# Will this change to a Trainium2 kernel pass its check?

The kernel runs 3 model parts in a row (stable3, qwenmoe, mobilellm) on the 8 cores of one Trainium2 chip. It is written with Tile and Bass and kept as a source tree under src/, which a build step joins into one file. The check builds it, runs it in the instruction-level simulator with the race detector on, and compares the outputs with a reference. The source before the change passes.

## The change

~~~diff
--- a/src/common/consts.py
+++ b/src/common/consts.py
@@ -1,7 +1,7 @@
 import ml_dtypes
 import numpy as np
 from src.common.norms import EPS
-from src.common.types import CORES
+from src.common.types import BF16, CORES, F32
 OWN = 12
 def tables():
     p = np.arange(128)
@@ -11,6 +11,14 @@
 def picks():
     t, i, core = np.arange(8 * OWN)[None, :, None], np.arange(OWN)[None, None, :], np.arange(CORES)[:, None, None]
     return t == OWN * (core // 2) + i
+def buffers(a, extra):
+    a.add("consts", (128, sum(t.shape[1] for t in (tables() | extra).values())), BF16, "start", "end")
+    a.add("picks", (8 * OWN, OWN), BF16, "start", "end")
+    a.add("ones", (128, 128), BF16, "start", "end")
+    a.add("ones32", (128, 128), F32, "start", "q_gate_up")
+    a.add("one", (128, 1), F32, "start", "end")
+    a.add("eps", (128, 1), F32, "start", "end")
+    a.bank("warm_ps", (128, 512), F32, 3)
 class Consts:
     def __init__(self, k, extra):
         self.k, self.at = k, {}
--- a/src/common/exchange.py
+++ b/src/common/exchange.py
@@ -1,6 +1,6 @@
 from src.common.types import EVERY_CORE
 class Exchange:
-    def __init__(self, k, out, stream=None):
+    def __init__(self, k, out, stream):
         self.k, self.out = k, out
         self.block = k.tc.collective(replica_groups=EVERY_CORE, shared_outs=[out], sems=1, stream=stream)
         self.cc = self.block.__enter__()
--- a/src/common/gains.py
+++ b/src/common/gains.py
@@ -1,4 +1,4 @@
-from src.common.types import BF16
+from src.common.types import BF16, F32
 VECTORS = [("stable3_g_m", 20, 5), ("stable3_b_m", 20, 5), ("qwenmoe_g_m", 16, 16), ("mobilellm_g_a", 9, 3), ("mobilellm_g_m", 9, 3)]
 COLUMNS = sum(n for _, n, _ in VECTORS)
 def load(k):
@@ -21,6 +21,8 @@
         at += n
     raise KeyError(name)
 def buffers(a):
+    a.add("gains", (128, COLUMNS), F32, "s_norm", "end")
+    a.bank("gains_ps", (128, COLUMNS), F32, 5)
     for name, n, step in VECTORS:
         a.add(f"raw_{name}", (n // step, 128 * step), BF16, "start", "s_norm")
 
--- a/src/mobilellm/finish.py
+++ b/src/mobilellm/finish.py
@@ -5,7 +5,7 @@
     parts = k.buf("m_parts")
     exchange.send(k.buf("m_part")[:], lambda r: parts[:, r, :, :])
 def run(k):
-    keep_warm(k, 5)
+    keep_warm(k, 2)
     with Section(k, "m_finish") as s:
         nc, own, parts, yT, y = k.nc, k.buf("m_part"), k.buf("m_parts"), k.buf("m_yT"), k.buf("m_y")
         ps = k.bank("m_y_ps")
--- a/src/mobilellm/mlp.py
+++ b/src/mobilellm/mlp.py
@@ -6,12 +6,12 @@
 from src.common.types import ACT
 from src.common.views import steps
 from src.mobilellm.config import BATCH, FC, HALVES, K, SEQS, STEP, WIDTH
-def run(k):
+def run(k, meanwhile):
     with Section(k, "m_mlp", banks=(2, 3, 4, 5, 6, 7)) as s:
         x = [k.bank(f"m_x3_ps{i}") for i, (lo, hi) in enumerate(HALVES)]
         summed = add_pairs(k, s, x)
         h_done, sq_done = norm(k, s, x, summed)
-        down(k, s, products(k, s, h_done, sq_done))
+        down(k, s, products(k, s, h_done, sq_done, meanwhile))
 def add_pairs(k, s, x):
     zs, done = k.buf("m_zs"), []
     for ps, (lo, hi) in zip(x, HALVES):
@@ -33,7 +33,7 @@
     for ps, (lo, hi) in zip(x, HALVES):
         s.mark("act", nc.scalar.copy(x3[:, lo:hi, :], ps[:]))
     return h_done, sq_done
-def products(k, s, h_done, sq_done):
+def products(k, s, h_done, sq_done, meanwhile):
     nc, h, t, r, sq = k.nc, k.buf("m_h"), k.buf("m_t"), k.buf("m_r3"), k.buf("m_sq3")
     ss, ready = k.bank("m_ss3_ps"), {}
     ps = {name: k.bank(f"m_{name}_ps") for name, bank in (("gate", 7), ("up", 4))}
@@ -47,6 +47,7 @@
                 total = s.mark("pe", accumulate(k, ss[:], [(k.const.ones[:], sq[:, j, :]) for j in range(K)]))
         ready[name] = s.mark("pe", mm)
         s.free(w, ready[name])
+    meanwhile(s)
     s.wait("dve", total)
     s.wait("dve", inverse_root_by_steps(k, s, r[:, 0, :], ss[:], WIDTH, r[:, 1, :], r[:, 2, :]))
     factor = r[:, 0, :].unsqueeze(1).to_broadcast([128, FC, BATCH])
--- a/src/mobilellm/plan.py
+++ b/src/mobilellm/plan.py
@@ -79,6 +79,6 @@
     views = (lambda t: t[0:E, 0:GROUP, :], lambda t: t[E : 2 * E, 0:GROUP, :], lambda t: t[0:E, GROUP:, :])
     return [Load("m_wo", (128, CHUNKS, WIDTH), BF16, [(view, w[h]) for h, view in enumerate(views)])]
 SHAPES = {"gate": (128, K, HIDDEN), "up": (128, K, HIDDEN), "down": (128, FC, WIDTH)}
-def mlp(k, names):
-    return [Load(f"m_w{n}", SHAPES[n], BF16, [(by_step, rows(k, f"w_{n}"))]) for n in names]
+def mlp(k):
+    return [Load(f"m_w{n}", SHAPES[n], BF16, [(by_step, rows(k, f"w_{n}"))]) for n in SHAPES]
 
--- a/src/schedule.py
+++ b/src/schedule.py
@@ -18,29 +18,20 @@
 import src.stable3.norm as s_norm
 import src.stable3.plan as s_plan
 from src.common.arena import Arena
-from src.common.consts import Consts
 from src.common.exchange import Spread
-from src.common import gains, norms
+from src.common import consts, gains, norms
 from src.common.kernel import Kernel
 from src.common.stream import Stream
 from src.common.to_first import Gather
-from src.common.types import BF16, ENGINE, F32
+from src.common.types import ENGINE
 STAGES = ["start", "s_norm", "s_gate_up", "s_down", "s_hand", "q_norm", "q_gate_up", "q_down", "q_hand", "m_attn", "m_out", "m_mlp", "m_finish", "end"]
 RING = 136 * 1024
 LIMIT = 207 * 1024
 ORDERED = {ENGINE.PE, ENGINE.Activation, ENGINE.DVE, ENGINE.Pool, ENGINE.SP}
 def plan():
     a = Arena(STAGES, RING, LIMIT)
-    a.add("consts", (128, 128 + 12 + 128 + 512 + 12 + 256), BF16, "start", "end")
-    a.add("picks", (96, 12), BF16, "start", "end")
-    a.add("ones32", (128, 128), F32, "start", "q_gate_up")
-    a.add("one", (128, 1), F32, "start", "end")
-    a.add("eps", (128, 1), F32, "start", "end")
+    consts.buffers(a, m_tables.tables())
     gains.buffers(a)
-    a.bank("gains_ps", (128, gains.COLUMNS), F32, 5)
-    a.bank("warm_ps", (128, 512), F32, 3)
-    a.add("gains", (128, gains.COLUMNS), F32, "s_norm", "end")
-    a.add("ones", (128, 128), BF16, "start", "end")
     s_plan.buffers(a)
     q_plan.buffers(a)
     m_plan.buffers(a)
@@ -50,69 +41,67 @@
     k = Kernel(tc, ins, outs, plan())
     with tc.tile_pool(name="sbuf", bufs=1) as k.sbuf, tc.psum_pool(name="psum", bufs=1) as k.psum, tc.manual_schedule(engines=ORDERED):
         k.stream = Stream(k, 0, RING)
-        load = k.stream.load
-        s_norm.load(k)
-        k.pid = k.nc.gpsimd.partition_id()
-        gains.load(k)
-        k.const = Consts(k, m_tables.tables())
-        load(s_plan.gate_up(k))
-        q_enter.load(k)
-        s_hand.load(k)
-        m_enter.load(k)
-        parts = Spread(k, k.buf("s_recv")[0:96, :])
-        norms.use_roots(k)
-        s_norm.run(k)
-        gains.run(k)
-        s_norm.transpose(k)
-        q_enter.gates(k)
-        s_gate_up.run(k)
-        norms.use_roots(k)
-        load(s_plan.down(k))
-        s_down.run(k)
-        s_hand.scatter(k, parts)
-        rows = Spread(k, k.buf("q_y0")[:], stream="second")
-        load(m_plan.cache(k, "k"))
-        load(q_plan.gate_up(k, 0) + q_plan.gate_up(k, 1))
-        s_hand.spread(k, rows)
-        m_cache.run(k)
-        parts = Spread(k, k.buf("q_recv")[:])
-        m_enter.rotation(k)
-        q_norm.run(k)
-        q_gate_up.run(k, 0)
-        q_gate_up.run(k, 1)
-        for x in (2, 3):
-            load(q_plan.gate_up(k, x))
-            q_gate_up.run(k, x)
-        load(q_plan.down(k, "down", 0, 1152))
-        norms.use_roots(k)
-        q_down.first(k)
-        load(m_plan.qk(k))
-        q_hand.send(k, parts)
-        halves = Spread(k, k.buf("m_zs")[:], stream="second")
-        m_enter.clear(k)
-        load(m_plan.cache(k, "v"))
-        load(m_plan.v(k))
-        load(m_plan.out(k))
-        q_down.Rest(k, 0).run()
-        q_down.Rest(k, 1).run()
-        third = q_down.Rest(k, 2)
-        m_attention.run(k, q_hand.hand_over(k, m_config.STEP), third.products)
-        load(m_plan.mlp(k, ("gate", "up")))
-        load(q_plan.down(k, "late", 1152, 2048))
-        load(m_plan.mlp(k, ("down",)))
-        s_hand.store(k, k.buf("q_y0"))
-        m_attention.send(k, halves)
-        rest = Spread(k, k.buf("q_recv2")[:], stream="rows")
-        third.copy_out()
-        q_down.Rest(k, 3).run()
-        q_down.Rest(k, 4).run()
-        q_hand.scatter_rows(k, rest)
-        last = Gather(k, k.buf("m_parts")[:])
-        m_mlp.run(k)
-        m_finish.send(k, last)
-        rest = Gather(k, k.buf("q_y1")[:], stream="rows")
-        q_hand.rows(k)
-        q_hand.send_rows(k, rest)
-        m_finish.run(k)
-        q_hand.store(k)
+        begin(k)
+        stable3(k)
+        parts = qwenmoe(k)
+        mobilellm(k, parts)
+def begin(k):
+    s_norm.load(k)
+    k.pid = k.nc.gpsimd.partition_id()
+    gains.load(k)
+    k.const = consts.Consts(k, m_tables.tables())
+    k.stream.load(s_plan.gate_up(k))
+    q_enter.load(k)
+    s_hand.load(k)
+    m_enter.load(k)
+def stable3(k):
+    sums = Spread(k, k.buf("s_recv")[0:96, :], "sums")
+    norms.use_roots(k)
+    s_norm.run(k)
+    gains.run(k)
+    s_norm.transpose(k)
+    q_enter.gates(k)
+    s_gate_up.run(k)
+    norms.use_roots(k)
+    k.stream.load(s_plan.down(k))
+    s_down.run(k)
+    s_hand.scatter(k, sums)
+    rows = Spread(k, k.buf("q_y0")[:], "rows")
+    k.stream.load(m_plan.cache(k, "k") + q_plan.gate_up(k, 0) + q_plan.gate_up(k, 1))
+    s_hand.spread(k, rows)
+    m_cache.run(k)
+    m_enter.rotation(k)
+def qwenmoe(k):
+    sums = Spread(k, k.buf("q_recv")[:], "sums")
+    q_norm.run(k)
+    for x in range(4):
+        k.stream.load(q_plan.gate_up(k, x) if x > 1 else [])
+        q_gate_up.run(k, x)
+    k.stream.load(q_plan.down(k, "down", 0, 1152))
+    norms.use_roots(k)
+    q_down.first(k)
+    k.stream.load(m_plan.qk(k))
+    q_hand.send(k, sums)
+    return [q_down.Rest(k, n) for n in range(5)]
+def mobilellm(k, rest):
+    halves = Spread(k, k.buf("m_zs")[:], "rows")
+    m_enter.clear(k)
+    k.stream.load(m_plan.cache(k, "v") + m_plan.v(k) + m_plan.out(k))
+    rest[0].run()
+    rest[1].run()
+    m_attention.run(k, q_hand.hand_over(k, m_config.STEP), rest[2].products)
+    k.stream.load(q_plan.down(k, "late", 1152, 2048) + m_plan.mlp(k))
+    s_hand.store(k, k.buf("q_y0"))
+    m_attention.send(k, halves)
+    parts = Gather(k, k.buf("m_parts")[:], "sums")
+    rest[2].copy_out()
+    rest[3].run()
+    m_mlp.run(k, rest[4].products)
+    m_finish.send(k, parts)
+    rest[4].copy_out()
+    q_hand.scatter_rows(k, Spread(k, k.buf("q_recv2")[:], "output"))
+    q_hand.rows(k)
+    q_hand.send_rows(k, Gather(k, k.buf("q_y1")[:], "output"))
+    m_finish.run(k)
+    q_hand.store(k)
 
~~~

## Review

The diff builds five q_down.Rest objects early and passes rest[4].products into m_mlp.run, whose Section names banks 2 to 7. Which banks and byte ranges do the plan files declare, with which stages from and to?

~~~text
$ grep -rnE 'a\.bank\(|a\.add\(|def bank|def add' src
src/qwenmoe/plan.py:6:    a.add("q_gates16", (TOKENS, EXPERTS), BF16, "start", "s_gate_up")
src/qwenmoe/plan.py:7:    a.add("q_gates", (128, EXPERTS, TOKENS), F32, "s_norm", "q_gate_up")
src/qwenmoe/plan.py:8:    a.add("q_y0", (TOKENS, 2560), BF16, "s_hand", "end")
src/qwenmoe/plan.py:9:    a.add("q_sq", (TOKENS, WIDTH), BF16, "q_norm", "q_gate_up")
src/qwenmoe/plan.py:10:    a.add("q_stat", (TOKENS, 4), F32, "q_norm", "q_gate_up")
src/qwenmoe/plan.py:11:    a.add("q_diagonal", (TOKENS, TOKENS), F32, "q_norm", "q_gate_up")
src/qwenmoe/plan.py:12:    a.add("q_r", (128, BLOCKS, TOKENS), F32, "q_norm", "q_gate_up")
src/qwenmoe/plan.py:15:        a.add(f"q_gate{i}", (128, len(PARTS), TOKENS), F32, "q_gate_up", "q_gate_up")
src/qwenmoe/plan.py:16:        a.add(f"q_sg{i}", (128, len(PARTS), TOKENS), F32, "q_gate_up", "q_gate_up")
src/qwenmoe/plan.py:17:        a.add(f"q_up{i}", (128, len(PARTS), TOKENS), F32, "q_gate_up", "q_gate_up")
src/qwenmoe/plan.py:18:    a.add("q_hidT", (128, len(CHUNKS), TOKENS), BF16, "q_gate_up", "m_out")
src/qwenmoe/plan.py:19:    a.add("q_twice", (128, len(CHUNKS), TOKENS), BF16, "q_gate_up", "q_down")
src/qwenmoe/plan.py:20:    a.add("q_part", (TOKENS, PASS_ON), BF16, "q_down", "q_hand")
src/qwenmoe/plan.py:21:    a.add("q_recv", (TOKENS, PASS_ON), BF16, "start", "q_hand")
src/qwenmoe/plan.py:22:    a.add("q_rest", (TOKENS, WIDTH), BF16, "q_hand", "m_finish")
src/qwenmoe/plan.py:23:    a.add("q_recv2", (TOKENS, WIDTH), BF16, "m_out", "m_finish")
src/qwenmoe/plan.py:24:    a.add("q_own", (OWN, WIDTH), BF16, "m_out", "end")
src/qwenmoe/plan.py:25:    a.add("q_y1", (TOKENS, WIDTH), BF16, "q_hand", "end")
src/qwenmoe/plan.py:26:    a.bank("q_r_ps", (128, TOKENS), F32, 4)
src/qwenmoe/plan.py:27:    a.bank("q_gates_ps", (128, EXPERTS, TOKENS), F32, 5)
src/qwenmoe/plan.py:29:        a.bank(f"q_{name}_ps", (128, len(PARTS), TOKENS), F32, i, 2 + i, i, 2 + i)
src/qwenmoe/plan.py:30:    a.bank("q_first_ps", (TOKENS, BANK), F32, 5, 6, 7)
src/qwenmoe/plan.py:32:        a.bank(f"q_rest_ps{n}", (TOKENS, span[3]), F32, bank)
src/qwenmoe/plan.py:33:    a.bank("q_sum_ps", (128, PASS_ON // 128, 12), F32, 0)
src/qwenmoe/plan.py:34:    a.bank("q_row_ps", (OWN, 512), F32, 0, 1, 0, 1, 0)
src/stable3/plan.py:6:    a.add("s_x", (TOKENS, WIDTH), BF16, "start", "s_norm")
src/stable3/plan.py:7:    a.add("s_c", (TOKENS, WIDTH), BF16, "s_norm", "s_norm")
src/stable3/plan.py:8:    a.add("s_stats", (TOKENS, 5, 6), F32, "s_norm", "s_norm")
src/stable3/plan.py:9:    a.add("s_mean", (TOKENS, 2), F32, "s_norm", "s_norm")
src/stable3/plan.py:10:    a.add("s_root", (TOKENS, 2), F32, "s_norm", "s_norm")
src/stable3/plan.py:12:    a.add("s_sg", (128, len(CHUNKS), TOKENS), F32, "s_gate_up", "s_gate_up")
src/stable3/plan.py:13:    a.add("s_hidT", (128, len(CHUNKS), TOKENS), BF16, "s_gate_up", "s_down")
src/stable3/plan.py:14:    a.add("s_part", (TOKENS, WIDTH), BF16, "s_down", "s_hand")
src/stable3/plan.py:15:    a.add("s_recv", (128, WIDTH), BF16, "start", "s_hand")
src/stable3/plan.py:16:    a.add("s_own", (128, SPLIT), BF16, "s_hand", "end")
src/stable3/plan.py:18:        a.bank(f"s_{name}_ps", (128, 5, TOKENS), F32, 2 * i, 2 * i + 1)
src/stable3/plan.py:19:    a.bank("s_down_ps", (TOKENS, BANK), F32, 3, 4, 5, 6, 7)
src/stable3/plan.py:20:    a.bank("s_row_ps", (128, SPLIT // PIECES), F32, 0, 1, 2, 3)
src/mobilellm/mlp.py:15:def add_pairs(k, s, x):
src/mobilellm/plan.py:5:    a.add("m_angle16", (1, 2, 128), BF16, "start", "s_hand")
(108 lines in all)
~~~

The grep listed declarations: q_hidT runs from q_gate_up to m_out (src/qwenmoe/plan.py:18), q_rest_ps banks come from a variable at line 32, and the listing stopped at 40 of 108. The diff moves rest[4].products into m_mlp. What do Rest.products and copy_out read, write and wait on?

~~~text
$ cat -n src/qwenmoe/down.py | sed -n '1,70p'
1	from src.common.section import Section
2	from src.qwenmoe.config import BANK, CHUNKS, PARTS, PASS_ON, SPANS
3	LAST = len(CHUNKS) - 1
4	def rows(c):
5	    return PARTS[CHUNKS[c][1]][1]
6	def weights(k, name, c):
7	    return k.stream["q_{}{}_{}".format(name, *CHUNKS[c])]
8	def first(k):
9	    with Section(k, "q_first") as s:
10	        twice, part = k.buf("q_twice"), k.buf("q_part")
11	        banks = [k.bank(f"q_first_ps{n}") for n in range(PASS_ON // BANK)]
12	        ready = []
13	        for c in range(LAST + 1):
14	            w = weights(k, "down", c)
15	            for n, ps in enumerate(banks):
16	                mm = k.nc.tensor.matmul(ps[:], twice[0 : rows(c), c, :], w[:, n * BANK : (n + 1) * BANK], start=c == 0, stop=c == LAST)
17	                ready += [s.mark("pe", mm)] if c == LAST else []
18	        for n, ps in enumerate(banks):
19	            lane = ("dve", "act")[n % 2]
20	            s.wait(lane, ready[n])
21	            s.mark(lane, k.evac(part[:, n * BANK : (n + 1) * BANK], ps[:], lane))
22	class Rest:
23	    def __init__(self, k, n):
24	        self.k, self.n = k, n
25	        self.name, self.at, self.to, self.width = SPANS[n]
26	        self.lane, self.tile = ("dve", "act")[n % 2], None
27	    def products(self, s):
28	        k, hidT = self.k, self.k.buf("q_hidT")
29	        self.tile = k.bank(f"q_rest_ps{self.n}")
30	        for c in range(LAST + 1):
31	            w = weights(k, self.name, c)[:, self.at : self.at + self.width]
32	            mm = k.nc.tensor.matmul(self.tile[:], hidT[0 : rows(c), c, :], w, start=c == 0, stop=c == LAST)
33	        return s.mark("pe", mm)
34	    def out(self, s, *marks):
35	        s.wait(self.lane, *marks)
36	        s.mark(self.lane, self.k.evac(self.k.buf("q_rest")[:, self.to : self.to + self.width], self.k.touch(self.tile)[:], self.lane))
37	    def run(self):
38	        with Section(self.k, f"q_rest{self.n}") as s:
39	            self.out(s, self.products(s))
40	    def copy_out(self):
41	        with Section(self.k, f"q_rest{self.n}_out") as s:
42	            self.out(s)
~~~

Rest.products reads q_hidT at line 32 and writes q_rest_ps; copy_out waits on no mark (lines 40 to 42). q_hidT ends at m_out. Hazards: q_hidT bytes reused, the shared bank, a lost copy wait, weight slots, collective order. How does the arena named in the diff place tiles and share bytes?

~~~text
$ cat -n src/common/arena.py | sed -n '1,70p'
1	from src.common.types import SIZE
2	BANK = 2048
3	BANKS = 8
4	STEP = 32
5	def per_partition(shape, dtype):
6	    n = SIZE[dtype]
7	    for d in shape[1:]:
8	        n *= d
9	    return n
10	class Arena:
11	    def __init__(self, stages, base, limit):
12	        self.order = {name: i for i, name in enumerate(stages)}
13	        self.base, self.limit = base, limit
14	        self.want, self.at, self.psum = {}, {}, {}
15	    def add(self, name, shape, dtype, first, last):
16	        assert name not in self.want, name
17	        span = (self.order[first], self.order[last])
18	        assert span[0] <= span[1], name
19	        size = -(-per_partition(shape, dtype) // STEP) * STEP
20	        self.want[name] = (shape, dtype, span, size)
21	    def bank(self, name, shape, dtype, *numbers):
22	        assert per_partition(shape, dtype) <= BANK and all(0 <= n < BANKS for n in numbers), name
23	        for i, n in enumerate(numbers):
24	            self.psum[name if len(numbers) == 1 else f"{name}{i}"] = (shape, dtype, n)
25	    def solve(self):
26	        placed = []
27	        for name, (_, _, span, size) in sorted(self.want.items(), key=lambda x: (-x[1][3], x[1][2])):
28	            busy = sorted((lo, hi) for lo, hi, s in placed if s[0] <= span[1] and span[0] <= s[1])
29	            at = self.base
30	            for lo, hi in busy:
31	                if at + size <= lo:
32	                    break
33	                at = max(at, hi)
34	            assert at + size <= self.limit, f"{name}: {at + size} bytes of {self.limit}"
35	            self.at[name] = at
36	            placed.append((at, at + size, span))
37	        return max(hi for _, hi, _ in placed)
~~~

Rest.products reads q_hidT, whose declared range in src/qwenmoe/plan.py:18 ends at m_out, while the diff calls it inside m_mlp.run. Which tiles of src/mobilellm/plan.py begin at m_mlp, with what sizes, and which banks do its PSUM tiles take?

~~~text
$ cat -n src/mobilellm/plan.py | sed -n '1,62p'
1	from src.common.stream import Load
2	from src.common.types import BF16, F32
3	from src.mobilellm.config import BATCH, CHUNKS, E, FC, GROUP, HALVES, HEAD_PAIRS, HEADS, HIDDEN, J, K, KV, ROWS, S4, S8, SEQS, SPAN, STEP, UNITS, WIDTH
4	def buffers(a):
5	    a.add("m_angle16", (1, 2, 128), BF16, "start", "s_hand")
6	    a.add("m_angle", (128, 2), F32, "s_hand", "s_hand")
7	    a.add("m_turn", (128, 2, 128), BF16, "s_hand", "m_attn")
8	    a.add("m_turn32", (128, 2, 128), F32, "s_hand", "s_hand")
9	    a.add("m_qb", (128, UNITS, 128), BF16, "start", "m_attn")
10	    a.add("m_kT", (128, UNITS, SPAN + 1), BF16, "s_hand", "m_attn")
11	    a.add("m_xg", (128, K, SEQS), BF16, "m_attn", "m_attn")
12	    a.add("m_sq", (128, K, SEQS), BF16, "m_attn", "m_attn")
13	    a.add("m_half", (128, K, SEQS), F32, "m_attn", "m_out")
14	    a.add("m_r", (128, SEQS), F32, "m_attn", "m_attn")
15	    a.add("m_rv", (SEQS, 1), F32, "m_attn", "m_attn")
16	    a.add("m_qk", (128, len(HEAD_PAIRS), SEQS), BF16, "m_attn", "m_attn")
17	    a.add("m_v", (SEQS, KV, 2, E), BF16, "m_attn", "m_attn")
18	    a.add("m_stat", (128, 2), F32, "m_attn", "m_attn")
19	    a.add("m_e", (128, SPAN), F32, "m_attn", "m_attn")
20	    a.add("m_p", (128, J, 2, S4), BF16, "start", "m_attn")
21	    a.add("m_pn", (128, SEQS), BF16, "start", "m_attn")
22	    a.add("m_pT", (S8, J, ROWS), BF16, "m_attn", "m_attn")
23	    a.add("m_pnT", (SEQS, ROWS), BF16, "m_attn", "m_attn")
24	    a.add("m_mix", (128, SEQS * HEADS), BF16, "m_attn", "m_attn")
25	    a.add("m_mixT", (128, CHUNKS, SEQS), BF16, "m_attn", "m_out")
26	    a.add("m_z", (128, K, SEQS), BF16, "m_attn", "m_out")
27	    a.add("m_zs", (128, 8, K, SEQS), BF16, "start", "m_mlp")
28	    a.add("m_h", (128, K, BATCH), BF16, "m_mlp", "m_mlp")
29	    a.add("m_sq3", (128, K, BATCH), BF16, "m_mlp", "m_mlp")
30	    a.add("m_x3", (128, K, BATCH), F32, "m_mlp", "m_finish")
31	    a.add("m_r3", (128, 3, BATCH), F32, "m_mlp", "m_mlp")
32	    a.add("m_t", (128, 3, FC, BATCH), F32, "m_mlp", "m_mlp")
33	    a.add("m_hidT", (128, FC, BATCH), BF16, "m_mlp", "m_mlp")
34	    a.add("m_part", (128, K, BATCH), BF16, "m_mlp", "m_finish")
35	    a.add("m_parts", (128, 8, K, BATCH), BF16, "q_hand", "m_finish")
36	    a.add("m_yT", (128, K, BATCH), BF16, "m_finish", "m_finish")
37	    a.add("m_y", (BATCH, WIDTH), BF16, "m_finish", "m_finish")
38	    banks(a)
39	def banks(a):
40	    a.bank("m_angle_ps", (128, 2), F32, 5)
41	    a.bank("m_cache_ps", (128, UNITS // 2, 2, S4), BF16, 6, 7, 6, 7)
42	    a.bank("m_ss_ps", (128, SEQS), F32, 5)
43	    a.bank("m_qk_ps", (128, len(HEAD_PAIRS), SEQS), F32, 6)
44	    a.bank("m_turn_ps", (128, HEADS + KV, SEQS), F32, 5)
45	    a.bank("m_rv_ps", (SEQS, 1), F32, 2)
46	    a.bank("m_v_ps", (SEQS, KV * E), F32, 6)
47	    a.bank("m_scores_ps", (128, SPAN), F32, 4)
48	    a.bank("m_pT_ps", (S8, J // 2, ROWS), BF16, 5, 7)
49	    a.bank("m_pnT_ps", (SEQS, ROWS), BF16, 3)
50	    a.bank("m_mix_ps", (128, 2, SEQS, HEADS), F32, 4)
51	    a.bank("m_fold_ps", (128, CHUNKS, SEQS), F32, 7)
52	    a.bank("m_out_ps", (128, K, SEQS), F32, 5)
53	    for i, (lo, hi) in enumerate(HALVES):
54	        a.bank(f"m_x3_ps{i}", (128, hi - lo, BATCH), F32, 5 + i)
55	        a.bank(f"m_down_ps{i}", (128, hi - lo, BATCH), F32, 3 + i)
56	    a.bank("m_ss3_ps", (128, BATCH), F32, 2)
57	    a.bank("m_gate_ps", (128, FC, BATCH), F32, 7)
58	    a.bank("m_up_ps", (128, FC, BATCH), F32, 4)
59	    a.bank("m_y_ps", (128, K, BATCH), F32, 4)
60	    a.bank("m_rows_ps", (BATCH, 128, STEP), F32, 5, 6, 7)
61	def cache(k, name):
62	    src = k.ins[f"mobilellm_{name}_past"][:, :, :, :].rearrange("b h (s j) e -> s (b h) (j e)", j=J)
~~~

The arena lets tiles with disjoint stage ranges share bytes (arena.py:27-36), and m_h, m_sq3, m_x3, m_r3, m_t, m_hidT and m_part begin at m_mlp (mobilellm/plan.py:28-34), after q_hidT's declared end. How does Kernel, imported in the diff, turn placements into buf, bank and touch?

~~~text
$ cat -n src/common/kernel.py | sed -n '1,70p'
1	import concourse.bass as bass
2	from src.common.arena import BANK
3	from src.common.types import LANES
4	class Kernel:
5	    def __init__(self, tc, ins, outs, arena):
6	        self.tc, self.nc, self.ins, self.outs, self.arena = tc, tc.nc, ins, outs, arena
7	        self.sbuf = self.psum = self.const = self.stream = self.pid = None
8	        self.tiles, self.turn = {}, 0
9	        self.touched = self.section = None
10	        self.lanes = {lane: tc.alloc_semaphore(f"lane_{lane}") for lane in LANES}
11	        self.ds = bass.ds
12	    def touch(self, tile):
13	        if self.touched is not None:
14	            self.touched[id(tile)] = tile
15	        return tile
16	    def buf(self, name):
17	        if name not in self.tiles:
18	            shape, dtype, _, _ = self.arena.want[name]
19	            self.tiles[name] = self.sbuf.tile(list(shape), dtype, name=name, offset=self.arena.at[name])
20	        return self.touch(self.tiles[name])
21	    def bank(self, name):
22	        shape, dtype, bank = self.arena.psum[name]
23	        if self.section and bank in self.section.banks:
24	            return self.section.view(bank, shape, dtype)
25	        return self.touch(self.psum.tile(list(shape), dtype, name=name, offset=bank * BANK))
26	    def evac(self, out, in_, engine=None):
27	        self.turn += 1
28	        if (engine or ("dve", "act")[self.turn % 2]) == "dve":
29	            return self.nc.vector.tensor_copy(out, in_)
30	        return self.nc.scalar.copy(out, in_)
~~~

kernel.py showed buf creating a pool tile at the arena's offset once per name, and bank returning a section view if the bank is the section's, else a new pool tile. The mlp Section holds banks 2 to 7. How does Section order its touched tiles and lanes, at entry and exit?

~~~text
$ cat -n src/common/section.py | sed -n '1,80p'
1	from src.common.arena import BANK
2	from src.common.types import F32, LANES
3	class Section:
4	    def __init__(self, k, name, banks=()):
5	        self.k, self.name, self.numbers, self.banks = k, name, banks, {}
6	        self.counts, self.seen, self.done, self.freed = {}, {}, {}, set()
7	    def __enter__(self):
8	        self.k.touched, self.k.section = {}, self
9	        self.block = self.k.tc.tile_critical(name=self.name, done=self.done)
10	        self.block.__enter__()
11	        self.banks = {n: self.k.touch(self.k.psum.tile([128, 512], F32, name=f"{self.name}{n}", offset=n * BANK)) for n in self.numbers}
12	        return self
13	    def view(self, n, shape, dtype):
14	        view, size = self.banks[n][0 : shape[0], :], 1
15	        view = view.bitcast(dtype) if dtype != F32 else view
16	        for d in shape[1:]:
17	            size *= d
18	        names = "abcd"[: len(shape) - 1]
19	        return view[:, 0:size].rearrange(f"p ({' '.join(names)}) -> p {' '.join(names)}", **dict(zip(names, shape[1:])))
20	    def mark(self, lane, inst):
21	        inst.then_inc(self.k.lanes[lane], 1)
22	        self.counts[lane] = self.counts.get(lane, 0) + 1
23	        return lane, self.counts[lane]
24	    def wait(self, lane, *marks):
25	        for other, n in marks:
26	            if self.seen.get((lane, other), 0) < n:
27	                getattr(self.k.nc, LANES[lane]).wait_ge(self.k.lanes[other], n)
28	                self.seen[lane, other] = n
29	    def free(self, tile, *marks):
30	        self.freed.add(id(tile))
31	        for lane, n in marks:
32	            self.done.setdefault((self.k.lanes[lane], n), []).append(tile)
33	    def __exit__(self, *error):
34	        if not error[0]:
35	            for lane, n in self.counts.items():
36	                rest = [tile for tile in self.k.touched.values() if id(tile) not in self.freed]
37	                self.done.setdefault((self.k.lanes[lane], n), []).extend(rest)
38	        self.k.touched = self.k.section = None
39	        return self.block.__exit__(*error)
~~~

section.py makes one tile_critical block that releases touched tiles only at the counts in done (lines 33-39), so m_mlp would hold q_hidT and m_t together. Whether their bytes meet depends on sizes. What constants set the sizes and SPANS, imported in down.py:2 and mobilellm/plan.py:3?

~~~text
$ grep -rnE '^(TOKENS|WIDTH|EXPERTS|BLOCKS|PARTS|CHUNKS|SPANS|PASS_ON|OWN|BATCH|E|FC|GROUP|HALVES|HEAD|HIDDEN|J|K|KV|S4|S8|SEQS|SPAN|STEP|UNITS|SPLIT|CORES|REST|LAST|COLUMNS|ROWS|SIZE|HEADS|HEAD_PAIRS|BANK|H|D|N|M|B|S)\b.* = ' src
src/qwenmoe/down.py:3:LAST = len(CHUNKS) - 1
src/qwenmoe/config.py:1:TOKENS = 96
src/qwenmoe/config.py:2:WIDTH = 2048
src/qwenmoe/config.py:3:EXPERTS = 3
src/qwenmoe/config.py:5:BLOCKS = EXPERTS + 1
src/qwenmoe/config.py:6:K = WIDTH // 128
src/qwenmoe/config.py:7:STEP = 16
src/qwenmoe/config.py:9:PARTS = [(0, 112), (112, 112), (224, 128)]
src/qwenmoe/config.py:10:CHUNKS = [(x, part) for x in range(BLOCKS) for part in range(len(PARTS))]
src/qwenmoe/config.py:11:PASS_ON = 1152
src/qwenmoe/config.py:12:BANK = 384
src/qwenmoe/config.py:13:SPANS = [("down", n * 384, n * 384, 384) for n in range(3)] + [("late", n * 448, 1152 + n * 448, 448) for n in range(2)]
src/qwenmoe/config.py:14:OWN = 12
src/stable3/norm.py:6:PARTS = 5
src/stable3/config.py:1:TOKENS = 96
src/stable3/config.py:2:WIDTH = 2560
src/stable3/config.py:3:HIDDEN = 864
src/stable3/config.py:4:K = WIDTH // 128
src/stable3/config.py:5:STEP = 5
src/stable3/config.py:6:CHUNKS = [(0, 128), (128, 128), (256, 128), (384, 128), (512, 112), (624, 112), (736, 128)]
src/stable3/config.py:7:PASS_ON = 2048
src/stable3/config.py:8:BANK = 512
src/stable3/config.py:10:OWN = 12
src/stable3/config.py:11:SPLIT = WIDTH // 2
src/stable3/gate_up.py:6:PARTS = ((0, PER_BANK), (PER_BANK, len(CHUNKS)))
src/mobilellm/config.py:1:BATCH = 48
src/mobilellm/config.py:2:WIDTH = 1152
src/mobilellm/config.py:3:K = WIDTH // 128
src/mobilellm/config.py:4:HALVES = ((0, 5), (5, K))
src/mobilellm/config.py:5:STEP = 3
src/mobilellm/config.py:6:SEQS = 12
src/mobilellm/config.py:8:KV = 3
src/mobilellm/config.py:9:GROUP = 3
src/mobilellm/config.py:10:HEADS = KV * GROUP
src/mobilellm/config.py:11:E = 64
src/mobilellm/config.py:13:HIDDEN = 384
src/mobilellm/config.py:14:FC = HIDDEN // 128
src/mobilellm/config.py:17:UNITS = CACHES // 2
src/mobilellm/config.py:19:ROWS = ROW + HALF * HEADS
src/mobilellm/config.py:20:S4, J = 48, 4
(50 lines in all)
~~~

Those lines give q_hidT 12 chunks of 96 BF16, 2304 bytes, and place rest[4] in the late span; CACHES, SPAN and ROW were cut off or missing. Which further arena tiles, buffers calls, bank choices and constants complete the placement of q_hidT against m_t and m_x3?

~~~text
$ grep -rnE '\.add\(f?"[^qsm]|\.add\(f?"\{|\.add\([^f"]|buffers\(|enumerate\(.*SPANS|zip\(.*SPANS|\b(CACHES|SPAN|ROW|HALF|S8|HEAD_PAIRS) .*= |^(CACHES|CORES|COLUMNS|SIZE|UNITS)\b|^CHUNKS|sbuf\.tile|psum\.tile' src
src/qwenmoe/norm.py:6:HALF = WIDTH // 2
src/qwenmoe/config.py:10:CHUNKS = [(x, part) for x in range(BLOCKS) for part in range(len(PARTS))]
src/qwenmoe/hand_over.py:21:        for n, (lo, hi, row) in enumerate(ROW_SPANS):
src/qwenmoe/plan.py:5:def buffers(a):
src/qwenmoe/plan.py:13:    turn.buffers(a, "q_xT", K, TOKENS, "q_norm", "q_gate_up")
src/qwenmoe/plan.py:31:    for n, (bank, span) in enumerate(zip((0, 1, 1, 0, 1), SPANS)):
src/stable3/config.py:6:CHUNKS = [(0, 128), (128, 128), (256, 128), (384, 128), (512, 112), (624, 112), (736, 128)]
src/stable3/plan.py:5:def buffers(a):
src/stable3/plan.py:11:    turn.buffers(a, "s_hT", K, TOKENS, "s_norm", "s_gate_up")
src/mobilellm/config.py:7:HALF = SEQS // 2
src/mobilellm/config.py:16:CACHES = SEQS * KV
src/mobilellm/config.py:17:UNITS = CACHES // 2
src/mobilellm/config.py:18:ROW = 64
src/mobilellm/config.py:21:S8 = 2 * S4
src/mobilellm/config.py:22:SPAN = PAST + 1
src/mobilellm/config.py:23:CHUNKS = 6
src/mobilellm/config.py:24:HEAD_PAIRS = [("q", 0), ("q", 128), ("q", 256), ("q", 384), ("q", 448), ("k", 0), ("k", 64)]
src/mobilellm/plan.py:4:def buffers(a):
src/schedule.py:34:    a.add("consts", (128, 128 + 12 + 128 + 512 + 12 + 256), BF16, "start", "end")
src/schedule.py:35:    a.add("picks", (96, 12), BF16, "start", "end")
src/schedule.py:36:    a.add("ones32", (128, 128), F32, "start", "q_gate_up")
src/schedule.py:37:    a.add("one", (128, 1), F32, "start", "end")
src/schedule.py:38:    a.add("eps", (128, 1), F32, "start", "end")
src/schedule.py:39:    gains.buffers(a)
src/schedule.py:42:    a.add("gains", (128, gains.COLUMNS), F32, "s_norm", "end")
src/schedule.py:43:    a.add("ones", (128, 128), BF16, "start", "end")
src/schedule.py:44:    s_plan.buffers(a)
src/schedule.py:45:    q_plan.buffers(a)
src/schedule.py:46:    m_plan.buffers(a)
src/common/turn.py:7:def buffers(a, name, chunks, tokens, first, last):
src/common/turn.py:9:        a.add(f"{name}{i}", (128, chunks // BANKS, tokens), BF16, first, last)
src/common/section.py:11:        self.banks = {n: self.k.touch(self.k.psum.tile([128, 512], F32, name=f"{self.name}{n}", offset=n * BANK)) for n in self.numbers}
src/common/section.py:30:        self.freed.add(id(tile))
src/common/gains.py:3:COLUMNS = sum(n for _, n, _ in VECTORS)
src/common/gains.py:23:def buffers(a):
src/common/gains.py:25:        a.add(f"raw_{name}", (n // step, 128 * step), BF16, "start", "s_norm")
src/common/stream.py:19:        return self.k.sbuf.tile(list(one.shape), one.dtype, name=one.name, offset=at)
src/common/types.py:8:CORES = 8
src/common/types.py:11:SIZE = {BF16: 2, F32: 4}
src/common/kernel.py:19:            self.tiles[name] = self.sbuf.tile(list(shape), dtype, name=name, offset=self.arena.at[name])
(48 lines in all)
~~~

rest[4] gets bank 1 (qwenmoe/plan.py:31), outside mlp's 2 to 7. First fit seats q_hidT at base+13920 (m_kT 7008 if PAST is 192, m_parts 6912) and m_x3 at the same offset, after m_t and m_y fill the lower gap. What does Tile do when an allocation meets an older tile's bytes?

~~~text
$ grep -rnE 'overlap|released|use.after|after release|[Dd]eadlock|tile_release|def tile_critical|pending_free' lib/concourse/tile.py
(library or docs, not printed)
~~~

The grep in lib/concourse/tile.py pointed to lines 78 to 93, on slot state without addresses and a scheduling deadlock, and to 751 to 780 on waits. From the placement of m_x3 on q_hidT's bytes: does Tile refuse such a pair, or let the newer tile take the bytes?

~~~text
$ cat -n lib/concourse/tile.py | sed -n '64,142p'
(library or docs, not printed)
~~~

Those tile.py lines describe logging and unseeded slots, so they did not show how overlapping placements are settled. kernel.py:19 passes offset to the pool's tile. Do the pages in docs/ say what a tile at an offset waits for, and what a critical block does with two such tiles?

~~~text
$ grep -rnE 'offset=.*tile|tile.*offset=|same bytes|overlapping tile|overlap.*(tile|slot)|(tile|slot).*overlap|last (use|access|reader)|older tile|waits? for (ever|itself)|cycle|tile_critical.*(releas|tile|done)' docs
(library or docs, not printed)
~~~

The page index docs/SKILL.md lines 167 and 168 pointed to pool tiles at an offset and to the Tile page's critical sections. The rule for a tile placed on an older one stays unread. What do pages on tiles with an offset say of waiting or refusal?

~~~text
$ grep -rnE '[( ]offset=[Nn0-9a-z_]*\)?.*(wait|releas|overlap|deadlock|refus|raise|free)|(deadlock|never).*(tile_critical|critical section)|(tile_critical|critical section).*(deadlock|hang|overlap)' docs
(library or docs, not printed)
~~~

The docs grep gave docs/trainium-docs/programming-models/02-tile.md line 48, cut short: tiles placed at offsets may share bytes, and the first write of a tile is held back until tiles written before it on those bytes are past their last use. With q_hidT and m_x3 both likely touched in the m_mlp block, that wait likely meets itself. Does the changed kernel pass?

## Verdict

1. The change moves rest[4].products from before m_mlp.run into it. Rest.products reads q_hidT (down.py:28-32), declared only to m_out (qwenmoe/plan.py:18). Before, that read preceded the m_mlp block.
2. Placement by arena.py:27-36, with PAST taken as 192 (unread): m_kT lies at 0 to 7008 past the base, m_parts at 7008 to 13920, q_y0 from 17248. With q_sq at 7008 and q_twice at 11104 to 13408, q_hidT (12*96*2=2304) takes 13920 to 16224. At m_mlp, q_recv2 holds 0 to 4096; m_t and m_y fill the gap from 4096, so m_x3 (9*48*4=1728) takes 13920 to 15648, inside q_hidT.
3. norm writes x3 (mlp.py:34) before the meanwhile call. One tile_critical block touches both tiles, and section.py:33-39 releases unfreed tiles at its final counts. 02-tile.md:48 makes m_x3's first write wait on earlier tiles there, so the block likely waits for q_hidT, which it releases itself: a cycle. A bad read is the alternative if Tile does not count the later read.
4. Banks: rest[4] uses bank 1 (qwenmoe/plan.py:31), outside mlp's 2 to 7; rest[2], also bank 1, is copied out earlier. The shared bank is closed as a hazard against the mlp section.
5. Open, weighed lower: collective stream names and order, copy_out's wait (down.py:40-42, no marks), weight slots, the consts width.

Forecast: deadlock.

## The check

~~~text
tile_stack_stable3_qwenmoe_mobilellm.py: 43 modules, 1285 lines
E   concourse.bass_interp.DeadlockException: Deadlock detected!
E   Tile m_sq3_2076 (needed by I-3303, InstRemoteWaitInc from src/common/section.py:10) is waiting for a slot of tag 'offset=154912 bytes=864 bufs=1 align_bytes=32' of pool 'sbuf' (bufs=1); live tiles on the bytes of that tag's free slots: q_hidT_919.
E   If tiles on the same bytes must be live at the same time, give one of them other bytes, for example with offset= or a larger ring window.
Core 0 deadlocked waiting for tile slot m_sq3_2076 (space=SB, bytes=110592, tag=Some("offset=154912 bytes=864 bufs=1 align_bytes=32_sbuf_95")) in I-3303
(cores stuck: [0]; every core's waits and its program are in check.log)
1 failed
~~~

## Finding the cause

The run ended in a build deadlock: m_sq3 waits for bytes held by q_hidT, at offset 154912 and 864 bytes. The forecast named the cycle, though with m_x3 as the waiting tile. In which order does m_mlp touch m_sq3, m_x3 and q_hidT, and where does meanwhile stand?

~~~text
$ cat -n src/mobilellm/mlp.py | sed -n '1,75p'
1	from src.common import rows
2	from src.common.gains import columns
3	from src.common.matmul import accumulate
4	from src.common.norms import inverse_root_by_steps
5	from src.common.section import Section
6	from src.common.types import ACT
7	from src.common.views import steps
8	from src.mobilellm.config import BATCH, FC, HALVES, K, SEQS, STEP, WIDTH
9	def run(k, meanwhile):
10	    with Section(k, "m_mlp", banks=(2, 3, 4, 5, 6, 7)) as s:
11	        x = [k.bank(f"m_x3_ps{i}") for i, (lo, hi) in enumerate(HALVES)]
12	        summed = add_pairs(k, s, x)
13	        h_done, sq_done = norm(k, s, x, summed)
14	        down(k, s, products(k, s, h_done, sq_done, meanwhile))
15	def add_pairs(k, s, x):
16	    zs, done = k.buf("m_zs"), []
17	    for ps, (lo, hi) in zip(x, HALVES):
18	        out = steps(ps[:, 0, 0:1], (SEQS, 4), (BATCH, hi - lo), (1, SEQS))
19	        halves = [steps(zs[:, half, lo, 0:1], (2 * K * SEQS, 4), (SEQS, hi - lo), (1, SEQS)) for half in (0, 1)]
20	        done.append(s.mark("pe", accumulate(k, out, [(k.const.ident, half) for half in halves])))
21	    return done
22	def norm(k, s, x, summed):
23	    nc, h, sq, x3, g = k.nc, k.buf("m_h"), k.buf("m_sq3"), k.buf("m_x3"), columns(k, "mobilellm_g_m")
24	    h_done, sq_done = [None, None], [None, None]
25	    for turn in range(2):
26	        mine, other = turn, 1 - turn
27	        (lo, hi), (lo2, hi2) = HALVES[mine], HALVES[other]
28	        s.wait("dve", summed[mine], *[m for m in (sq_done[mine],) if m])
29	        s.wait("act", summed[other], *[m for m in (h_done[other],) if m])
30	        h_done[mine] = s.mark("dve", nc.vector.tensor_mul(h[:, lo:hi, :], x[mine][:], g[:, lo:hi].unsqueeze(2).to_broadcast([128, hi - lo, BATCH])))
31	        sq_done[other] = s.mark("act", nc.scalar.activation(sq[:, lo2:hi2, :], x[other][:], ACT.Square))
32	    s.wait("act", *h_done)
33	    for ps, (lo, hi) in zip(x, HALVES):
34	        s.mark("act", nc.scalar.copy(x3[:, lo:hi, :], ps[:]))
35	    return h_done, sq_done
36	def products(k, s, h_done, sq_done, meanwhile):
37	    nc, h, t, r, sq = k.nc, k.buf("m_h"), k.buf("m_t"), k.buf("m_r3"), k.buf("m_sq3")
38	    ss, ready = k.bank("m_ss3_ps"), {}
39	    ps = {name: k.bank(f"m_{name}_ps") for name, bank in (("gate", 7), ("up", 4))}
40	    s.wait("pe", *h_done)
41	    for name in ("gate", "up"):
42	        w = k.stream[f"m_w{name}"]
43	        for c in range(FC):
44	            mm = accumulate(k, ps[name][:, c, :], [(w[:, j, rows.columns(c, STEP)], h[:, j, :]) for j in range(K)])
45	            if (name, c) == ("gate", 0):
46	                s.wait("pe", *sq_done)
47	                total = s.mark("pe", accumulate(k, ss[:], [(k.const.ones[:], sq[:, j, :]) for j in range(K)]))
48	        ready[name] = s.mark("pe", mm)
49	        s.free(w, ready[name])
50	    meanwhile(s)
51	    s.wait("dve", total)
52	    s.wait("dve", inverse_root_by_steps(k, s, r[:, 0, :], ss[:], WIDTH, r[:, 1, :], r[:, 2, :]))
53	    factor = r[:, 0, :].unsqueeze(1).to_broadcast([128, FC, BATCH])
54	    for i, name in enumerate(("gate", "up")):
55	        s.wait("dve", ready[name])
56	        scaled = s.mark("dve", nc.vector.tensor_mul(t[:, i, :, :], ps[name][:], factor))
57	        if name == "gate":
58	            s.wait("act", scaled)
59	            silu = s.mark("act", nc.scalar.activation(t[:, 2, :, :], t[:, 0, :, :], ACT.Silu))
60	    s.wait("dve", scaled, silu)
61	    return s.mark("dve", nc.vector.tensor_mul(k.buf("m_hidT")[:], t[:, 1, :, :], t[:, 2, :, :]))
62	def down(k, s, hid_done):
63	    hidT, w, part = k.buf("m_hidT"), k.stream["m_wdown"], k.buf("m_part")
64	    s.wait("pe", hid_done)
65	    for i, ((lo, hi), lane) in enumerate(zip(HALVES, ("act", "dve"))):
66	        ps = k.bank(f"m_down_ps{i}")
67	        for j in range(lo, hi):
68	            mm = accumulate(k, ps[:, j - lo, :], [(w[:, c, rows.columns(j, STEP)], hidT[:, c, :]) for c in range(FC)])
69	        s.wait(lane, s.mark("pe", mm))
70	        s.mark(lane, k.evac(part[:, lo:hi, :], ps[:], lane))
~~~

The diff also moves the Spread call on q_recv2 behind m_finish.send, where the Gather call on q_y1 already stood. q_hidT's longer life would push m_mlp tiles onto bytes q_recv held until q_hand. When does an Exchange close its block?

~~~text
$ cat -n src/common/exchange.py | sed -n '1,60p'
1	from src.common.types import EVERY_CORE
2	class Exchange:
3	    def __init__(self, k, out, stream):
4	        self.k, self.out = k, out
5	        self.block = k.tc.collective(replica_groups=EVERY_CORE, shared_outs=[out], sems=1, stream=stream)
6	        self.cc = self.block.__enter__()
7	        (self.sem,) = self.cc.sems
8	    def close(self):
9	        self.block.__exit__(None, None, None)
10	class Spread(Exchange):
11	    def send(self, in_, pattern):
12	        self.send_all([(self.out, in_)], pattern)
13	    def send_all(self, pieces, pattern):
14	        kind = "rearrange" if "S" in pattern.split("->")[0] else "repeat"
15	        n = sum(self.cc.remote_dma_broadcast_einops(out, in_, remote_sem=self.sem, **{kind: pattern}) for out, in_ in pieces)
16	        self.cc.wait_inc(self.sem, n, acquire=[self.out])
17	        self.close()
~~~

mlp.py showed m_h, m_sq3 and m_x3 fetched at line 23 and meanwhile called at line 50, in one Section; exchange.py showed Spread closing its block in send_all, with q_recv's acquire before it. Does the kernel build and pass once q_hidT keeps its bytes through m_mlp?

The scheduler reports m_sq3, at offset 154912 with 864 bytes, waiting for bytes that q_hidT still holds. src/qwenmoe/plan.py:18 ends q_hidT at m_out, so arena.py:28 lets m_mlp tiles share its bytes. The change passes rest[4].products into m_mlp.run, and mlp.py:50 calls it inside the m_mlp Section, where down.py:28 touches q_hidT. That Section also touches m_sq3 (mlp.py:23). The waiting instruction comes from section.py:10, where that Section's block is opened, and section.py:33-37 lists q_hidT for release only at the final counts of that block, so the block likely waits for itself. The line m_mlp.run(k, rest[4].products) in src/schedule.py set it off; the old code ran Rest 4 before m_mlp.run.

~~~diff
--- a/src/qwenmoe/plan.py
+++ b/src/qwenmoe/plan.py
@@ -15,7 +15,7 @@
         a.add(f"q_gate{i}", (128, len(PARTS), TOKENS), F32, "q_gate_up", "q_gate_up")
         a.add(f"q_sg{i}", (128, len(PARTS), TOKENS), F32, "q_gate_up", "q_gate_up")
         a.add(f"q_up{i}", (128, len(PARTS), TOKENS), F32, "q_gate_up", "q_gate_up")
-    a.add("q_hidT", (128, len(CHUNKS), TOKENS), BF16, "q_gate_up", "m_out")
+    a.add("q_hidT", (128, len(CHUNKS), TOKENS), BF16, "q_gate_up", "m_mlp")
     a.add("q_twice", (128, len(CHUNKS), TOKENS), BF16, "q_gate_up", "q_down")
     a.add("q_part", (TOKENS, PASS_ON), BF16, "q_down", "q_hand")
     a.add("q_recv", (TOKENS, PASS_ON), BF16, "start", "q_hand")
~~~

The arena likely still fits its limit and seats m_sq3 and m_x3 off q_hidT's bytes, so the m_mlp block no longer waits for itself. The kernel likely builds and passes; the collective streams and their order, not followed to their end, remain the main doubt.

~~~text
tile_stack_stable3_qwenmoe_mobilellm.py: 43 modules, 1285 lines
Relative error of output 0 in the simulator: 3.004e-03
Relative error of output 1 in the simulator: 4.413e-03
Relative error of output 2 in the simulator: 5.823e-03
1 passed
~~~

## Why

The change passes rest[4].products into m_mlp.run, and src/mobilellm/mlp.py:50 calls it inside the m_mlp Section. There src/qwenmoe/down.py:28 touches q_hidT, whose range in src/qwenmoe/plan.py:18 still ended at m_out, so src/common/arena.py:28 let m_sq3, which starts at m_mlp, share its bytes. The same Section touches m_sq3 (mlp.py:23), and src/common/section.py:33-37 lists q_hidT for release only at that block's final counts, so the block waited for its own release. Tile's scheduler reported this deadlock at the build, with m_sq3 waiting and q_hidT live on its bytes. Extending q_hidT's range to m_mlp, the sole edit, made the check pass.

In these runs, the build deadlocked where the m_mlp Section touched both q_hidT and m_sq3 on shared bytes, and passed where q_hidT was last read before that Section or had its range extended to m_mlp.

Read before the verdict: src/qwenmoe/down.py:1-70, src/common/arena.py:1-70, src/mobilellm/plan.py:1-62, src/common/kernel.py:1-70, src/common/section.py:1-80, lib/concourse/tile.py:64-142.
